# Will this change to a Trainium2 kernel pass its check?

The kernel runs 3 model parts in a row (internlm, longf, tinymoe) on the 8 cores of one Trainium2 chip. It is written with Tile and Bass and kept as a source tree under src/, which a build step joins into one file. The check builds it, runs it in the instruction-level simulator with the race detector on, and compares the outputs with a reference. The source before the change passes.

## The change

~~~diff
--- a/src/internlm/output.py
+++ b/src/internlm/output.py
@@ -5,20 +5,21 @@
 from src.common.types import CORES, ENGINE, F32, P
 from src.internlm.config import FAR_COLUMNS, OWN, QUERIES, READ, ROWS, SPOT, TILES
 HALVES = rows.columns(0, READ, READ // 2)
-def near_part(k, link, plan, i, engines=("act", "dve")):
-    part = plan.near_part.take()
+def near_part(k, plan, i, engines=("act", "dve")):
+    part = plan.shares[i] = plan.near_part.take()
     for columns, engine in zip(HALVES, engines):
         bank = (k.parts if i else k.far).take("share", [P, READ // 2], F32)
         chain(k.nc, bank[:], [(plan.mixed[i][:, g, :], plan.w_near[:, g, columns]) for g in range(QUERIES)])
         copy(k.nc, engine, part[:, columns], bank[:])
-    rows.scatter(link, plan.near_parts[i][:], part[:])
+def send_part(link, plan, i):
+    rows.scatter(link, plan.near_parts[i][:], plan.shares[i][:])
 def own_rows(plan, i):
     return plan.y_rows[(i - 1) * SPOT : (i - 1) * SPOT + ROWS, :] if i else plan.y_first[:]
 def sum_rows(k, plan, i):
     out, spot = own_rows(plan, i), slice((i - 1) * SPOT, (i - 1) * SPOT + ROWS) if i else slice(0, ROWS)
     mine = k.consts.ident[: OWN + ROWS, i * ROWS : (i + 1) * ROWS]
     for columns, engine in zip(HALVES, ("act", "dve")):
-        bank = k.flips.take("sums", [P, READ // 2], F32)[spot, :]
+        bank = (k.flips if i else k.lone).take("sums", [P, READ // 2], F32)[spot, :]
         chain(k.nc, bank, [(mine, plan.x_rows[:, columns]), (k.consts.owners(), plan.near_parts[i][:, columns])])
         copy(k.nc, engine, out[:, columns], bank)
 def near_sum(k, link, plan, i):
--- a/src/internlm/plan.py
+++ b/src/internlm/plan.py
@@ -64,7 +64,7 @@
         self.small = s.ring("small", [P, 4, QUERIES], F32, 4, "attn1")
         self.mix = k.area(X_OWN, Y_ALL).ring("mix", [P, QUERIES, P], BF16, TILES, "attn1-attn2")
         self.scaled, self.flipped, self.projected, self.raws, self.heads = {}, {}, {}, {}, {}
-        self.scores, self.scored, self.weighted, self.mixed, self.far_sums = {}, {}, {}, {}, {}
+        self.scores, self.scored, self.weighted, self.mixed, self.shares, self.far_sums = {}, {}, {}, {}, {}, {}
     def angles_of(self, i):
         part = next(n for n, tiles in enumerate(ANGLE_PARTS) if i in tiles)
         return [t[:, i - ANGLE_PARTS[part][0], :] for t in self.angles[part]]
--- a/src/schedule.py
+++ b/src/schedule.py
@@ -84,7 +84,8 @@
             "flip_weights": lambda i, *engines: attention1.flip_weights(k, p, i, engines or ("dve", "act")),
             "score": lambda i: attention1.score_heads(k, p, i),
             "mix": lambda i: attention1.mix_values(k, p, i),
-            "near_part": lambda i, *engines: output1.near_part(k, self.link, p, i, engines or ("act", "dve")),
+            "near_part": lambda i, *engines: output1.near_part(k, p, i, engines or ("act", "dve")),
+            "send_part": lambda i: output1.send_part(self.link, p, i),
             "near_sum": lambda i: output1.near_sum(k, self.link, p, i),
             "heads": lambda i: output1.gather_heads(self.link, p, i),
             "far_out": lambda i: output1.project_far(k, p, i),
--- a/src/score.py
+++ b/src/score.py
@@ -30,6 +30,7 @@
 end_weights = step("end_weights")
 mix = step("mix")
 near_part = step("near_part")
+send_part = step("send_part")
 near_sum = step("near_sum")
 heads = step("heads")
 far_out = step("far_out")
@@ -77,37 +78,39 @@
 load_lift = step("load_lift")
 load_lower = step("load_lower")
 INTERNLM = (
-    spread_gain(), wake(20), scale(0), flip(0), stats(0), load_w_o(), load_biases(), load_rows(), load_lift(1, 0),
+    spread_gain(), wake(20), scale(0), flip(0), stats(0), load_w_o(), load_biases(), load_rows(),
     kv(0, 0), scale(1), flip(1), stats(1), kv(0, 1), raise_key(), turn_key(), scale(2), load_heads(), load_far(),
     kv(1, 0), kv(1, 1), flip_key(), flip(2), stats(2), q(1, 0), q(1, 1), scale(3), raise_heads(1), turn(1), kv(2, 0),
     flip(3), stats(3), kv(2, 1), flip_heads(1), q(2, 0), score(1), begin_weights(1), q(2, 1), raise_heads(2), end_weights(1), turn(2),
-    kv(3, 0), late_consts(), kv(3, 1), flip_weights(1), scale(4), q(3, 0), flip_heads(2), mix(1), q(3, 1), raise_heads(3),
-    score(2), begin_weights(2), turn(3), near_part(1, "act", "act"), square(4, 0), flip(4), flip_heads(3), end_weights(2), score(3),
-    near_consts(), flip_weights(2, "act", "act"), begin_weights(3), kv(4, 0), mix(2), kv(4, 1), end_weights(3), flip_weights(3), near_part(2),
-    square(4, 1), add_squares(4), mix(3), q(4, 0), near_part(3), q(4, 1), raise_heads(4), turn(4),
+    kv(3, 0), late_consts(), kv(3, 1), flip_weights(1), scale(4), q(3, 0), flip_heads(2), mix(1), heads(1), q(3, 1), raise_heads(3),
+    score(2), begin_weights(2), turn(3), near_part(1, "act", "act"), send_part(1), square(4, 0), flip(4), flip_heads(3), end_weights(2),
+    score(3), near_consts(), flip_weights(2, "act", "act"), begin_weights(3), kv(4, 0), mix(2), heads(2), kv(4, 1), end_weights(3),
+    flip_weights(3), near_part(2), send_part(2), square(4, 1), add_squares(4), mix(3), q(4, 0), near_part(3), send_part(3), q(4, 1),
+    raise_heads(4), turn(4),
 )
 CROSSING = (
-    near_sum(1), wake(10), near_sum(2), wake(10), near_sum(3), wake(10), mark_sent(1), load_lift(1, 1, after=1), load_lift(0, 1),
-    flip2(0), project2(0), flip2(1), project2(1), wake(4), flip2(2), project2(2, 1, 2), mark(2), hold_sends(2), heads(1),
+    near_sum(1), wake(10), near_sum(2), wake(10), near_sum(3), wake(10),
+    flip2(0), project2(0), flip2(1), project2(1), wake(4), flip2(2), mark(1), hold_sends(1), heads(3), load_lift(1, 0, after=1),
+    project2(2, 1, 2),
 )
 LONGF = (
-    near_attend(0), near_attend(1), near(0), wake(16), near_attend(2), near_attend(3), heads(2), mark_sent(3),
-    load_lift(0, 0, after=3), load_lower(0), load_small(),
+    near_attend(0), near_attend(1), near(0), wake(16), near_attend(2), near_attend(3), mark_sent(2),
+    load_lift(1, 1, after=2), load_lift(0), load_small(),
     flip_heads(4), score(4), project2(2, 0), q(0, 0), begin_weights(4), q(0, 1), raise_query(), flip_rows(),
-    near(1), far_out(1), near(2), near(3), far_copy(1), near(4), wake(8), near(5), near(6), heads(3),
+    near(1), far_out(1), near(2), near(3), far_copy(1), near(4), wake(8), near(5), near(6), mark_sent(3), load_lower(0, after=3),
     end_weights(4), far_out(2), far_copy(2), flip_weights(4), wake(8), mix(4),
-    near(7), near_part(4, "act", "act"), near(8), heads(4), mark_sent(4), load_lift(2, 1, after=4), load_lift(2, 0),
+    near(7), near_part(4, "act", "act"), near(8), send_part(4), mark_sent(4), load_lift(2, 1, after=4), load_lift(2, 0), heads(4),
     merge_gains(), turn_query(), far_out(3), far_copy(3), weigh2(0), flip_query(), wake(8),
 )
 TINYMOE = (
-    flip3(), keep3(), lift(0, 0), flip_weights2(0), mix2(0), weigh2(1), lift(0, 1), near_sum(4), score(0), lift(0, 2), begin_weights(0),
-    flip_weights2(1), mix2(1), lift(0, 3), end_weights(0), scales(), lift(1, 0), flip_weights(0), factors(), lift(1, 1), mix(0), heads(0),
-    gate(0), flip2(3), far_out(4), far_copy(4), project2(3), lift(1, 2), weigh2(2), lift(1, 3), weigh2(3), gate(1), flip_weights2(2),
-    flip_weights2(3), mix2(2), mix2(3), load_own(), links(0), own(0), near_part(0), load_lower(1), load_lift(3),
-    load_lower(2), far_out(0), far_copy(0), lift(2, 0), lift(2, 1),
-    spread_norm(0), spread_norm(1), first_sum(), lower(0), lift(2, 2), lift(2, 3), own(1), gate(2), lower(1), own(2), mark_sent(6),
-    load_lift(4, after=6), load_lower(3), load_lower(4), expert(3), own_lift(0), own_lift(1), own_lift(2),
+    flip3(), keep3(), lift(0, 0), lift(0, 1), flip_weights2(0), lift(0, 2), mix2(0), weigh2(1), lift(0, 3), near_sum(4), score(0), lift(1, 0),
+    begin_weights(0), flip_weights2(1), lift(1, 1), mix2(1), end_weights(0), scales(), lift(1, 2), flip_weights(0), factors(), lift(1, 3),
+    mix(0), heads(0), gate(0), flip2(3), lift(2, 0), gate(1), project2(3), lift(2, 1), weigh2(2), lift(2, 2), weigh2(3), lift(2, 3),
+    flip_weights2(2), far_out(4), far_copy(4), mix2(2), flip_weights2(3), mix2(3), load_own(), links(0), own(0), load_lower(1), load_lift(3),
+    load_lower(2), spread_norm(0), far_out(0), far_copy(0), near_part(0), send_part(0),
+    spread_norm(1), lower(0), gate(2), lower(1), own(1), expert(3), own(2), mark_sent(6), load_lift(4, after=6), load_lower(3), load_lower(4),
+    expert(4), own_lift(0), own_lift(1), own_lift(2), first_sum(),
     own_lower(0), own_lower(1), own_lower(2), own(3), own_lower(3), own_lower(4), own_lower(5), own(4), links(1), send_far(),
-    store_near(1, 2, 3, 4), store_far(), expert(4), own(5), lower(4), finish(0), own(6), own(7), finish(1), finish(2),
+    store_near(1, 2, 3, 4), store_far(), lower(4), own(5), finish(0), own(6), own(7), finish(1), finish(2),
 )
 
~~~

## Review

The diff reorders steps in src/score.py, splits near_part from send_part, and moves the first sums bank to k.lone. How does src/schedule.py define the steps that the change reorders or renames?

~~~text
$ cat -n src/schedule.py | sed -n '1,80p'
1	from contextlib import ExitStack
2	from src import score
3	from src.common.exchange import exchange
4	from src.common.pe import keep_warm
5	from src.common.program import Program
6	from src.common.types import ENGINE, F32, P
7	from src.internlm import attention as attention1
8	from src.internlm import loads as loads1
9	from src.internlm import output as output1
10	from src.internlm import qkv as qkv1
11	from src.internlm import tokens as tokens1
12	from src.internlm.config import TILES as TILES1
13	from src.internlm.plan import Plan as Plan1
14	from src.longf import attention as attention2
15	from src.longf import loads as loads2
16	from src.longf import near, own
17	from src.longf import params as params2
18	from src.longf import qkv as qkv2
19	from src.longf import tokens as tokens2
20	from src.longf.plan import Plan as Plan2
21	from src.tinymoe import experts as experts3
22	from src.tinymoe import loads as loads3
23	from src.tinymoe import output as output3
24	from src.tinymoe import tokens as tokens3
25	from src.tinymoe.pipeline import Pipeline
26	from src.tinymoe.plan import Plan as Plan3
27	LATER_SENDS = 9
28	class Schedule:
29	    def __init__(self, k):
30	        self.k = k
31	        self.one, self.two, self.three = Plan1(k), Plan2(k), Plan3(k)
32	        self.links = ExitStack()
33	        self.link = self.mark = None
34	        self.steps = self.internlm() | self.longf() | self.tinymoe()
35	    def connect(self, outs, sends, stream=None, spare=0):
36	        self.links.close()
37	        self.link = self.links.enter_context(exchange(self.k.tc, outs, sends, stream, spare))
38	    def play(self, steps):
39	        for step in steps:
40	            self.mark = step.after
41	            self.steps[step.name](*step.numbers)
42	    def load(self, loads):
43	        self.k.stream.load(loads, self.mark)
44	    def begin(self):
45	        self.load(loads1.first_loads(self.k, self.one))
46	        self.core, self.pool_core = self.k.nc.sync.partition_id(), self.k.nc.gpsimd.partition_id()
47	        one, two = self.one, self.two
48	        near = [t for i in range(1, TILES1) for t in (one.near_parts[i], one.y_near[i])]
49	        arrivals = (*near, *one.mix_all, two.near_mix_all, two.near_parts, two.near_out_rows)
50	        self.connect([t[:] for t in arrivals], len(arrivals), spare=LATER_SENDS)
51	    def internlm(self):
52	        k, p = self.k, self.one
53	        def kv(i, c):
54	            if c == 0:
55	                qkv1.open_bank(k, p, i)
56	            qkv1.project(k, p, i, c, (1, 2), c == 0, (i, c) == (0, 1))
57	        def q(i, c):
58	            if (i, c) == (0, 0):
59	                qkv1.open_bank(k, p, i)
60	            qkv1.project(k, p, i, c, (0,), (i, c) == (0, 0), c == 1)
61	        return {
62	            "load_w_o": lambda: self.load(loads1.output_loads(k, p, self.core)),
63	            "load_far": lambda: self.load(loads1.far_loads(k, p, self.pool_core)),
64	            "stats": lambda i: tokens1.statistics(k, p, i, self.pool_core),
65	            "square": lambda i, half: tokens1.square_half(k, p, i, half),
66	            "add_squares": lambda i: tokens1.add_squares(k, p, i, self.pool_core),
67	            "flip": lambda i: tokens1.flip_tokens(k, p, i),
68	            "spread_gain": lambda: tokens1.spread_gain(k, p),
69	            "scale": lambda i: tokens1.scale_tokens(k, p, i),
70	            "kv": kv,
71	            "q": q,
72	            "raise_heads": lambda i: qkv1.scale_heads(k, p, i),
73	            "raise_key": lambda: qkv1.scale_heads(k, p, 0, qkv1.KEY),
74	            "raise_query": lambda: qkv1.scale_heads(k, p, 0, qkv1.QUERY),
75	            "turn": lambda i: qkv1.turn_heads(k, p, i),
76	            "turn_key": lambda: qkv1.turn_heads(k, p, 0, qkv1.KEY),
77	            "turn_query": lambda: qkv1.turn_heads(k, p, 0, qkv1.QUERY),
78	            "flip_key": lambda: qkv1.flip_heads(k, p, 0, qkv1.KEY),
79	            "flip_query": lambda: qkv1.flip_heads(k, p, 0, qkv1.QUERY),
80	            "flip_heads": lambda i: qkv1.flip_heads(k, p, i),
~~~

The rest of src/schedule.py is needed as well. What do lines 80 to 159 say about the step table and the first sum?

~~~text
$ cat -n src/schedule.py | sed -n '80,159p'
80	            "flip_heads": lambda i: qkv1.flip_heads(k, p, i),
81	            "weigh": lambda i: attention1.weigh(k, p, i),
82	            "begin_weights": lambda i: attention1.begin_weights(k, p, i),
83	            "end_weights": lambda i: attention1.end_weights(k, p, i),
84	            "flip_weights": lambda i, *engines: attention1.flip_weights(k, p, i, engines or ("dve", "act")),
85	            "score": lambda i: attention1.score_heads(k, p, i),
86	            "mix": lambda i: attention1.mix_values(k, p, i),
87	            "near_part": lambda i, *engines: output1.near_part(k, self.link, p, i, engines or ("act", "dve")),
88	            "near_sum": lambda i: output1.near_sum(k, self.link, p, i),
89	            "heads": lambda i: output1.gather_heads(self.link, p, i),
90	            "far_out": lambda i: output1.project_far(k, p, i),
91	            "far_copy": lambda i: output1.copy_far(k, p, i),
92	            "first_sum": lambda: output1.sum_rows(k, p, 0),
93	            "send_far": lambda: output1.send_far(self.link, p),
94	            "store_near": lambda *tiles: output1.store_near(k, p, tiles),
95	            "store_far": lambda: output1.store_far(k, self.link, p),
96	        }
97	    def longf(self):
98	        k, p = self.k, self.two
99	        def own_links():
100	            self.connect([t[:] for t in (p.mix_all, p.midT_all, *p.parts, self.one.near_parts[0])], 5, "own")
101	        def last_links():
102	            arrivals = (p.midT_all[:], self.three.parts[:], self.three.y_all[:], self.one.far[:, :, :], self.one.first[:, :, :])
103	            self.connect(arrivals, 4, "last")
104	        group = attention2.near_group()
105	        tile = attention2.tile_group
106	        near_steps = (
107	            lambda: near.begin_projection(k, p, self.one),
108	            lambda: near.end_projection(k, p),
109	            lambda: near.norm_mid(k, p),
110	            lambda: near.flip_mid(k, p),
111	            lambda: near.lift(k, p),
112	            lambda: near.begin_lower(k, p),
113	            lambda: near.lower(k, self.link, p),
114	            lambda: near.sum_parts(k, p),
115	            lambda: near.norm_sums(k, self.link, p),
116	        )
117	        near_attention = (
118	            lambda: attention2.score_heads(k, p, group),
119	            lambda: attention2.soften(k, p, group),
120	            lambda: attention2.flip_weights(k, p, group),
121	            lambda: (attention2.mix_values(k, p, group, p.near_mix[:]), attention2.gather_near(self.link, p)),
122	        )
123	        own_steps = (
124	            lambda: attention2.scatter_own(self.link, p),
125	            lambda: own.project(k, p),
126	            lambda: own.gather_mid(k, self.link, p),
127	            lambda: own.scatter_parts(self.link, p, 0),
128	            lambda: own.scatter_parts(self.link, p, 1),
129	            lambda: own.add(k, p),
130	            lambda: own.finish(k, p),
131	            lambda: own.send(self.link, p),
132	        )
133	        return {
134	            "mark": lambda n: k.marks.pass_by(k.nc.tensor, n),
135	            "mark_sent": lambda n: k.marks.pass_by(k.nc.gpsimd, n),
136	            "hold_sends": lambda n: k.marks.hold_sends(n),
137	            "late_consts": lambda: k.consts.late(),
138	            "wake": lambda n: keep_warm(k.nc, k.flips.take("warm", [P, P], F32)[:], k.consts.ident[:], n),
139	            "warm": lambda n, bank=0: keep_warm(k.nc, k.arena.psum("warm", [P, 512], F32, bank)[:], p.w_o[:, 0, 0:512], 2 * n),
140	            "near_consts": lambda: near.constants(k, p),
141	            "flip_rows": lambda: params2.flip_rows(k, p),
142	            "spread_norm": lambda n: own.spread_norm(k, p, n),
143	            "flip2": lambda j: tokens2.flip_tokens(k, p, self.one, j),
144	            "project2": lambda j, *parts: qkv2.project(k, p, j, *parts or (qkv2.KEY, qkv2.QUERY, qkv2.VALUE)),
145	            "links": lambda n: (own_links, last_links)[n](),
146	            "load_heads": lambda: self.load(loads2.head_loads(k, p, self.pool_core)),
147	            "load_biases": lambda: self.load(loads2.bias_loads(k, p, self.core)),
148	            "load_rows": lambda: self.load(loads2.row_loads(k, p)),
149	            "load_own": lambda: loads2.load_own_rows(k, p, self.one),
150	            "weigh2": lambda j: attention2.weigh(k, p, tile(j)),
151	            "flip_weights2": lambda j: attention2.flip_weights(k, p, tile(j)),
152	            "mix2": lambda j: attention2.mix_values(k, p, tile(j), attention2.owned(p, j)),
153	            "near_attend": lambda n: near_attention[n](),
154	            "near": lambda n: near_steps[n](),
155	            "own": lambda n: own_steps[n](),
156	            "own_lift": lambda f: own.lift(k, p, f),
157	            "own_lower": lambda s: own.lower(k, p, s),
158	        }
159	    def tinymoe(self):
~~~

In src/schedule.py first_sum calls sum_rows with 0. What do the last lines say about the tinymoe loads and the playing order?

~~~text
$ cat -n src/schedule.py | sed -n '159,205p'
159	    def tinymoe(self):
160	        k, p = self.k, self.three
161	        sums, hidden = {}, {}
162	        def lift(x, *quarters):
163	            for quarter in quarters or range(4):
164	                experts3.lift(k, p, x, quarter, sums.setdefault(x, []))
165	        def gate(x):
166	            hidden[x] = experts3.gate(k, p, x, sums[x])
167	        pipeline = Pipeline(k.tc)
168	        def step(x):
169	            hidden[x] = pipeline.step(k, p, x, hidden[x - 1], self.sums)
170	        def lower(x):
171	            if x == 0:
172	                self.sums = experts3.output_banks(k)
173	            experts3.lower(k, p, x, hidden[x], self.sums)
174	        last_steps = (
175	            lambda: (output3.partial(k, p, self.sums), output3.scatter(self.link, p)),
176	            lambda: output3.finish(k, self.link, p),
177	            lambda: self.link.collect(
178	                [self.two.landed, p.landed],
179	                lambda: (own.store_output(k, self.two), output3.store(k, p)),
180	                ENGINE.SP,
181	                ENGINE.Activation,
182	            ),
183	        )
184	        return {
185	            "load_small": lambda: self.load(loads3.small_loads(k, p)),
186	            "load_lift": lambda x, *which: self.load(loads3.lift_loads(k, p, x, which or (0, 1))),
187	            "load_lower": lambda x: self.load(loads3.lower_loads(k, p, x)),
188	            "merge_gains": lambda: tokens3.merge_gains(k, p, self.two),
189	            "flip3": lambda: tokens3.flip_tokens(k, p, self.two),
190	            "keep3": lambda: tokens3.keep_tokens(k, p, self.two),
191	            "scales": lambda: tokens3.scales(k, p),
192	            "factors": lambda: tokens3.factors(k, p),
193	            "lift": lift,
194	            "gate": gate,
195	            "lower": lower,
196	            "expert": step,
197	            "finish": lambda n: last_steps[n](),
198	        }
199	def run(tc, ins, outs, stack):
200	    with tc.manual_schedule():
201	        s = Schedule(Program(tc, ins, outs, stack))
202	        s.begin()
203	        for steps in (score.INTERNLM, score.CROSSING, score.LONGF, score.TINYMOE):
204	            s.play(steps)
205	        s.links.close()
~~~

Lines 168 to 173 of src/schedule.py show that expert(x) runs pipeline.step with hidden[x - 1] and that lower(0) opens the output banks. The change draws a bank from k.lone for the first sum. Where does src/common/program.py place lone, flips, parts and far?

~~~text
$ cat -n src/common/program.py | sed -n '1,29p'
1	from src.common.arena import END, SMALL, Area, Arena, Banks
2	from src.common.consts import Consts
3	from src.common.order import Marks
4	from src.common.stream import Stream
5	CONSTANTS_END = SMALL + 1376
6	class Program:
7	    def __init__(self, tc, ins, outs, stack):
8	        self.tc, self.nc, self.ins, self.outs = tc, tc.nc, ins, outs
9	        self.arena = Arena(tc, stack)
10	        self.consts = Consts(self.nc, Area(self.arena, SMALL, CONSTANTS_END))
11	        self.marks = Marks(tc)
12	        self.stream = Stream(tc, self.marks)
13	        self.flips = Banks(self.arena, [0, 1])
14	        self.spread = Banks(self.arena, [2, 3, 4, 5])
15	        self.pairs = Banks(self.arena, [2, 3])
16	        self.wide = Banks(self.arena, [4, 5, 0, 1], width=2)
17	        self.turns = Banks(self.arena, [5, 4])
18	        self.mixes = Banks(self.arena, [5])
19	        self.heads = Banks(self.arena, [7, 6])
20	        self.parts = Banks(self.arena, [4, 5])
21	        self.far = Banks(self.arena, [6, 7])
22	        self.near = Banks(self.arena, [2, 3])
23	        self.scores = Banks(self.arena, [4, 5, 0, 1, 0, 1, 0, 1, 0, 1])
24	        self.sums = Banks(self.arena, [6, 7])
25	        self.lifts = Banks(self.arena, [2, 3, 4, 5])
26	        self.lone = Banks(self.arena, [0])
27	        self.own = Banks(self.arena, [0, 4, 5])
28	    def area(self, start=CONSTANTS_END, end=END):
29	        return Area(self.arena, start, end)
~~~

How does src/common/arena.py check the clash of two tiles, by phase names or by real program order, and how do rings and PSUM banks come about?

~~~text
$ cat -n src/common/arena.py | sed -n '1,64p'
1	from math import prod
2	from src.common.types import BYTES
3	SLOT = 36_864
4	A, B, C, D = (n * SLOT for n in range(4))
5	SMALL = 4 * SLOT
6	END = 212_800
7	BANK = 2048
8	PHASES = ("load", "attn1", "proj1", "attn2", "crit2", "ffn2", "moe", "moe2", "out")
9	def size_of(shape, dtype):
10	    return -(-prod(shape[1:]) * BYTES[dtype] // 32) * 32
11	class Arena:
12	    def __init__(self, tc, stack):
13	        self.pool = stack.enter_context(tc.sbuf_pool(name="arena", bufs=1))
14	        self.banks = stack.enter_context(tc.psum_pool(name="banks", bufs=1))
15	        self.spots = []
16	        self.count = 0
17	    def fresh(self, name):
18	        self.count += 1
19	        return f"{name}_{self.count}"
20	    def claim(self, name, at, size, life):
21	        first, last = (PHASES.index(x) for x in (life.split("-") * 2)[:2])
22	        assert at % 32 == 0 and at + size <= END, (name, at, size)
23	        for other, lo, hi, since, until in self.spots:
24	            clash = at < hi and lo < at + size and first <= until and since <= last
25	            assert not clash, f"{name} and {other} share bytes"
26	        self.spots.append((name, at, at + size, first, last))
27	    def put(self, name, shape, dtype, at):
28	        label = self.fresh(name)
29	        return self.pool.tile(list(shape), dtype, name=label, tag=label, offset=at)
30	    def sbuf(self, name, shape, dtype, at, life):
31	        self.claim(name, at, size_of(shape, dtype), life)
32	        return self.put(name, shape, dtype, at)
33	    def psum(self, name, shape, dtype, bank):
34	        assert bank + -(-prod(shape[1:]) * BYTES[dtype] // BANK) <= 8, name
35	        label = self.fresh(name)
36	        return self.banks.tile(list(shape), dtype, name=label, tag=label, offset=bank * BANK)
37	class Area:
38	    def __init__(self, arena, start, end):
39	        self.arena, self.at, self.end = arena, start, end
40	    def _room(self, name, shape, dtype, count=1):
41	        at = self.at
42	        self.at += size_of(shape, dtype) * count
43	        assert self.at <= self.end, f"{name} ends at {self.at}, past {self.end}"
44	        return at
45	    def take(self, name, shape, dtype, life):
46	        return self.arena.sbuf(name, shape, dtype, self._room(name, shape, dtype), life)
47	    def ring(self, name, shape, dtype, count, life):
48	        return Ring(self.arena, name, shape, dtype, self._room(name, shape, dtype, count), count, life)
49	class Banks:
50	    def __init__(self, arena, banks, width=1):
51	        self.arena, self.places, self.turn = arena, banks[::width], 0
52	    def take(self, name, shape, dtype):
53	        bank = self.places[self.turn % len(self.places)]
54	        self.turn += 1
55	        return self.arena.psum(name, shape, dtype, bank)
56	class Ring:
57	    def __init__(self, arena, name, shape, dtype, at, count, life):
58	        self.arena, self.name, self.shape, self.dtype, self.at, self.count, self.turn = arena, name, list(shape), dtype, at, count, 0
59	        self.size = size_of(shape, dtype)
60	        arena.claim(name, at, self.size * count, life)
61	    def take(self):
62	        at = self.at + self.size * (self.turn % self.count)
63	        self.turn += 1
64	        return self.arena.put(self.name, self.shape, self.dtype, at)
~~~

How many lift banks does each expert in src/tinymoe/experts.py hold, and until which step?

~~~text
$ cat -n src/tinymoe/experts.py | sed -n '1,42p'
1	from src.common.pe import chain
2	from src.common.types import ALU, F32, FN, P
3	from src.tinymoe.config import BANK_COLUMNS, EXPERTS, HIDDEN_STEPS, SOURCE_WIDTH, STEPS, TOKENS, WIDTH
4	from src.tinymoe.tokens import ORDER
5	def lift_banks(k, count=2):
6	    return [k.lifts.take("lift", [P, HIDDEN_STEPS, TOKENS], F32) for _ in range(count)]
7	def lift_matrix(k, plan, w, bank, steps):
8	    for f in steps:
9	        last = chain(k.nc, bank[:, f, :], [(w[:, s, f * P : (f + 1) * P], plan.hT[:, s, :]) for s in ORDER])
10	    return last
11	def lift(k, plan, x, quarter, sums):
12	    which, half = divmod(quarter, 2)
13	    if half == 0:
14	        sums += lift_banks(k, 1)
15	    lift_matrix(k, plan, (plan.gate, plan.up)[which][x], sums[which], (2 * half, 2 * half + 1))
16	def gate(k, plan, x, sums):
17	    nc = k.nc
18	    gated, lifted, hidden = plan.gated.take(), plan.lifted.take(), plan.hidden.take()
19	    wide = [P, HIDDEN_STEPS, TOKENS]
20	    nc.vector.tensor_tensor(gated[:], sums[0][:], plan.root[:].unsqueeze(1).to_broadcast(wide), ALU.mult)
21	    nc.scalar.activation(gated[:], gated[:], FN.Silu)
22	    nc.vector.tensor_tensor(lifted[:], sums[1][:], plan.factor[:, x, :].unsqueeze(1).to_broadcast(wide), ALU.mult)
23	    nc.vector.tensor_tensor(hidden[:], gated[:], lifted[:], ALU.mult)
24	    return hidden
25	def lower(k, plan, x, hidden, sums):
26	    if x == EXPERTS - 1:
27	        for c, bank in enumerate(sums):
28	            residual(k, plan, c, bank)
29	    for c, bank in enumerate(sums):
30	        for f in range(HIDDEN_STEPS):
31	            columns = plan.down[x][:, f, c * BANK_COLUMNS : (c + 1) * BANK_COLUMNS]
32	            first, last = (x, f) == (0, 0), (x, f) == (EXPERTS - 1, HIDDEN_STEPS - 1)
33	            end = k.nc.tensor.matmul(bank[:], lhsT=hidden[:, f, :], rhs=columns, start=first, stop=last, skip_group_check=True)
34	    return end
35	def residual(k, plan, c, bank):
36	    for at in range(0, BANK_COLUMNS, 2 * P):
37	        s = (c * BANK_COLUMNS + at) // (2 * P) % (SOURCE_WIDTH // (2 * P))
38	        for b in range(2):
39	            out = bank[:, at + b : at + 2 * P : 2]
40	            k.nc.tensor.matmul(out, lhsT=plan.yT[:, 2 * s + b, :], rhs=k.consts.eighth[:], start=False, stop=False, skip_group_check=True)
41	def output_banks(k):
42	    return [k.arena.psum("down3", [TOKENS, BANK_COLUMNS], F32, bank) for bank in (1, 6, 7)][: WIDTH // BANK_COLUMNS]
~~~

src/tinymoe/experts.py lines 11 to 15 take one lift bank at quarters 0 and 2, and gate reads both. The change puts lift(1, 0) between score(0) and begin_weights(0): on which of banks 4 and 5 does src/internlm/attention.py put score(0), and who reads it last?

~~~text
$ cat -n src/internlm/attention.py | sed -n '1,42p'
1	from src.common.evac import copy
2	from src.common.pe import chain, flip
3	from src.common.softmax import exponents, normalize
4	from src.common.types import BF16, F32, P
5	from src.internlm.config import HEAD, QUERIES, SCALE, TILES
6	BANK_TILES = 4
7	LATER = (0, TILES - 1)
8	def score(k, plan, i, g):
9	    ring = (k.pairs if i else k.parts) if i < BANK_TILES else k.wide
10	    out = ring.take("score", [P, i + 1, P], F32)
11	    query, keys = plan.qkT[:, i, g, :], plan.qkT[:, :, QUERIES, :]
12	    for first in range(0, i + 1, BANK_TILES):
13	        last = min(first + BANK_TILES, i + 1)
14	        k.nc.tensor.matmul(out[:, first:last, :], lhsT=query, rhs=keys[:, first:last, :], start=True, stop=last <= i)
15	    chain(k.nc, out[:, i, :], [(k.consts.ident[:], k.consts.upto[:])], start=False)
16	    return out
17	def score_heads(k, plan, i):
18	    plan.scores[i] = [score(k, plan, i, g)[:].rearrange("t j r -> t (j r)") for g in range(QUERIES)]
19	def begin_weights(k, plan, i):
20	    tiles = plan.weighted[i] = [plan.weights.take() for _ in range(QUERIES)]
21	    flat = [t[:].rearrange("t j r -> t (j r)")[:, : (i + 1) * P] for t in tiles]
22	    plan.scored[i] = flat, plan.small.take()[:]
23	    exponents(k.nc, flat, plan.scores[i], SCALE, plan.scored[i][1])
24	def end_weights(k, plan, i):
25	    normalize(k.nc, *plan.scored[i])
26	def weigh(k, plan, i):
27	    score_heads(k, plan, i)
28	    begin_weights(k, plan, i)
29	    end_weights(k, plan, i)
30	def flip_weights(k, plan, i, engines=("dve", "act")):
31	    count = i + 1
32	    turned = plan.weightsT.take()
33	    for g, engine in enumerate(engines):
34	        bank = (k.flips if i in LATER else k.turns).take("turn", [P, count, P], BF16)
35	        flip(k.nc, bank, [plan.weighted[i][g][:, j, :] for j in range(count)], k.consts.ident)
36	        copy(k.nc, engine, turned[:, :count, g, :], bank[:])
37	    plan.weighted[i] = turned
38	def mix_values(k, plan, i):
39	    out = (k.sums if i in LATER else k.mixes).take("mix", [HEAD, QUERIES, P], F32)
40	    chain(k.nc, out[:], [(plan.v[:, j, :], plan.weighted[i][:, j]) for j in range(i + 1)])
41	    plan.mixed[i] = plan.mix.take()
42	    copy(k.nc, "act", plan.mixed[i][:], out[:])
~~~

src/internlm/attention.py lines 9 and 10 take score(0) from parts, banks 4 and 5, and begin_weights(0) reads the tiles at line 23, so lift(1, 0) may land on a live score tile. Does docs/ describe the release of a pool tile, the tag and offset arguments, and the refusal of a read after release?

~~~text
$ grep -rnE '[Rr]eleas|offset=|same (tag|slot|offset)|deadlock' docs
(library or docs, not printed)
~~~

The docs grep pointed to docs/trainium-docs/programming-models/02-tile.md lines 48 to 61 on overlapping offsets and line 246 on generated releases. What happens to a read of the older tile after the newer tile's first write?

~~~text
$ cat -n docs/trainium-docs/programming-models/02-tile.md | sed -n '46,68p'
(library or docs, not printed)
~~~

The Tile page says of tiles placed with offset= that the first write on shared bytes waits for the last use of tiles written earlier; so lift(1, 0) on bank 4 likely waits for the ACT exponents of begin_weights(0). Open is that lift(1, 0) stands before the release of bank 4 by begin_weights(0). How does the Manual schedule section, from line 182 on, treat a write traced ahead of the last use of the older tile?

~~~text
$ cat -n docs/trainium-docs/programming-models/02-tile.md | sed -n '182,212p'
(library or docs, not printed)
~~~

Lines 184 to 206 of the Tile page keep the written order of each listed engine (of all, if none is listed) inside the region, and name as one case of a deadlock at the compile an instruction whose pool slot is freed by nothing but a later instruction of its own engine. Bank 0 is still open: which steps in src/longf/own.py hold lone and own tiles around first_sum, and who reads them?

~~~text
$ cat -n src/longf/own.py | sed -n '1,71p'
1	from src.common.evac import copy
2	from src.common.norms import add_parts, scale_and_shift, standardize_pairs
3	from src.common.pe import chain, cut, flip
4	from src.common.types import ALU, BF16, CORES, F32, FN, P
5	from src.longf.config import EPS, HALF, HIDDEN_STEPS, NORMS, OWN, ROW_DOWN, ROW_NORMS, ROW_O, ROWS, ROWS_A_TILE, STEPS, TILES, TOKENS, WORKERS
6	from src.longf.params import norm_of, up_bias
7	BLOCKS = HALF // P
8	LAST = ("g_m", "b_m")
9	def project(k, plan):
10	    out = k.lone.take("out2", [P, HALF], F32)
11	    k.nc.tensor.matmul(out[:], lhsT=k.consts.ident[:], rhs=plan.x_own[:], start=True, stop=False, skip_group_check=True)
12	    pairs = [(k.consts.row(ROW_O, ROWS, OWN), plan.rows[:]), *((plan.mix_all[:, r, :], plan.w_o[:, r, :]) for r in range(WORKERS))]
13	    for n, (lhsT, w) in enumerate(pairs):
14	        for h in range(2):
15	            columns, last = w[:, h * HALF : (h + 1) * HALF], n == len(pairs) - 1
16	            k.nc.tensor.matmul(out[h * OWN : (h + 1) * OWN, :], lhsT=lhsT, rhs=columns, start=False, stop=last, skip_group_check=True)
17	    standardize_pairs(k.nc, plan.wide[:], out[:], EPS, plan.scratch.take(), k.consts.half[:])
18	def gather_mid(k, link, plan):
19	    bank = k.lone.take("flip", [P, BLOCKS, P], BF16)
20	    flip(k.nc, bank, cut(plan.wide[:]), k.consts.ident)
21	    for s in range(STEPS):
22	        h, b = divmod(s, BLOCKS)
23	        gain, bias = norm_of(plan, "a", s)
24	        scale_and_shift(k.nc, ("dve", "act")[h], plan.midT[:, s, :], bank[:, b, h * OWN : (h + 1) * OWN], gain, bias)
25	    link.gather(plan.midT_all[:], plan.midT[:], "R p s t -> S p R s t")
26	    k.nc.vector.tensor_single_scalar(plan.eighth[:], plan.params[:, 0:STEPS, ROW_DOWN], 1.0 / CORES, ALU.mult)
27	def spread_norm(k, plan, n):
28	    out = k.sums.take("spread", [P, HALF], F32)
29	    for h in range(2):
30	        row = k.consts.row(ROW_NORMS + NORMS.index(LAST[n]), ROWS, OWN)
31	        chain(k.nc, out[h * OWN : (h + 1) * OWN, :], [(row, plan.rows[:, h * HALF : (h + 1) * HALF])])
32	    copy(k.nc, "act", plan.norms[:, n, :], out[:])
33	def lift(k, plan, f):
34	    bank = k.own.take("hidden2", [P, TOKENS], F32)
35	    chain(k.nc, bank[:], [(plan.w_up[:, s, f * P : (f + 1) * P], plan.midT_all[:, :, s, :]) for s in range(STEPS)])
36	    k.nc.scalar.activation(plan.hidden[:, f, :], bank[:], FN.Gelu_apprx_tanh, bias=up_bias(plan, f))
37	def lower(k, plan, s):
38	    bank = k.own.take("down2", [P, TOKENS], F32)
39	    chain(k.nc, bank[:], [(plan.w_down[:, f, s * P : (s + 1) * P], plan.hidden[:, f, :]) for f in range(HIDDEN_STEPS)])
40	    sums, bias = bank[:].rearrange("p (r t) -> p r t", t=OWN), plan.eighth[:, s : s + 1]
41	    part = plan.part[s // BLOCKS][:, :, s % BLOCKS, :]
42	    if s % 2:
43	        k.nc.scalar.activation(part, sums, FN.Identity, bias=bias)
44	    else:
45	        k.nc.vector.tensor_scalar_add(part, sums, bias)
46	def scatter_parts(link, plan, h):
47	    link.scatter(plan.parts[h][:], plan.part[h][:].rearrange("p r s t -> p r (s t)"), "R p S c -> S p R c")
48	def add(k, plan):
49	    for h in range(2):
50	        out = plan.total[:, h * BLOCKS : (h + 1) * BLOCKS, :].rearrange("p s t -> p (s t)")
51	        add_parts(k.nc, out, plan.parts[h][:])
52	def finish(k, plan):
53	    bank = k.lone.take("rows", [P, BLOCKS, P], F32)
54	    for s in range(STEPS):
55	        h, b = divmod(s, BLOCKS)
56	        pairs = [(t[:, s, :], k.consts.ident[:]) for t in (plan.midT, plan.total)]
57	        chain(k.nc, bank[h * OWN : (h + 1) * OWN, b, :], pairs)
58	    standardize_pairs(k.nc, plan.wide[:], bank[:].rearrange("p b c -> p (b c)"), EPS, plan.scratch.take(), k.consts.half[:])
59	    for out, op, n in ((plan.wide, ALU.mult, 0), (plan.y, ALU.add, 1)):
60	        k.nc.vector.tensor_tensor(out[:], plan.wide[:], plan.norms[:, n, :], op)
61	def send(link, plan):
62	    y = plan.y[:].rearrange("p (s t) -> p s t", s=STEPS)
63	    plan.landed = link.to_first([plan.midT_all[:]], [(lambda rank: plan.midT_all[:, rank], y)])
64	def store_output(k, plan):
65	    tiles = k.outs[1][:, :].rearrange("(j r t) (h c) -> h j t r c", j=TILES, t=ROWS_A_TILE, h=2)
66	    for h, queue in enumerate((k.nc.scalar, k.nc.sync)):
67	        for j in range(TILES):
68	            at = h * OWN + j * ROWS_A_TILE
69	            mine = slice(at, at + ROWS_A_TILE)
70	            queue.dma_start(out=tiles[h, j][:, 0, :], in_=plan.y[mine, :])
71	            queue.dma_start(out=tiles[h, j][:, 1:, :], in_=plan.midT_all[mine, 1:].rearrange("p r s t -> p r (s t)"))
~~~

src/longf/own.py lines 9 to 46 use lone and own tiles with ACT or DVE as their readers inside each step, so the tiles that own.py leaves on bank 0 ahead of first_sum are freed by ACT or DVE, not by a later PE instruction. Open is bank 4: which engines does exponents in src/common/softmax.py use, and does normalize read a score bank after lift(1, 0)?

~~~text
$ cat -n src/common/softmax.py | sed -n '1,18p'
1	from src.common.types import ALU, FN, FREE
2	def exponents(nc, weights, scores, scale, small):
3	    for n, score in enumerate(scores):
4	        low, bias, total = (small[:, m, n : n + 1] for m in range(3))
5	        nc.vector.reduce_max(low, score, axis=FREE, negate=True)
6	        if scale == 1.0:
7	            bias = low
8	        else:
9	            nc.vector.tensor_single_scalar(bias, low, scale, ALU.mult)
10	        nc.scalar.activation(weights[n], score, FN.Exp, bias=bias, scale=scale, accum_out=total)
11	def normalize(nc, weights, small):
12	    for n, tile in enumerate(weights):
13	        total, inverse = (small[:, m, n : n + 1] for m in (2, 3))
14	        nc.vector.reciprocal(inverse, total)
15	        nc.vector.tensor_scalar_mul(tile, tile, inverse)
16	def softmax(nc, weights, scores, scale, small):
17	    exponents(nc, weights, scores, scale, small)
18	    normalize(nc, weights, small)
~~~

src/common/softmax.py lines 5 and 10 read the scores on DVE and ACT, and normalize reads no score bank, so lift(1, 0) on bank 4 waits for engines other than its own. The descriptor reset of remote transfers stays unread. Does the changed kernel pass the check?

## Verdict

1. The change splits near_part from send_part, moves heads, weight loads, lifts, gates and marks, and puts first_sum on lone, bank 0.
2. Bank 4 weighs most: lift(1, 0) likely takes it between score(0) and begin_weights(0). The Tile page adds a wait for the last use, and its manual schedule names as one case of a deadlock a pool slot freed by nothing but a later instruction of the same engine; softmax.py lines 5 and 10 read on DVE and ACT, begin_weights(0) directly follows lift(1, 0), and what these reads need from PE is written before lift(1, 0), so PE waits without a cycle.
3. down3 holds banks 1, 6 and 7 from lower(0) (experts.py line 42). first_sum now follows lower(0); flips would touch bank 1, lone does not. Bank 0 readers in own.py are ACT or DVE.
4. Lifts and weights: lift(2, 0) follows gate(0), and each load precedes its reader.
5. Open: the reset of remote descriptors after the moved heads was not read; likely harmless. Result: passes.

Forecast: passes.

## The check

~~~text
tile_stack_internlm_longf_tinymoe.py: 40 modules, 1610 lines
Relative error of output 0 in the simulator: 3.739e-03
Relative error of output 1 in the simulator: 7.063e-03
Relative error of output 2 in the simulator: 8.013e-03
1 passed
~~~

## What the pass rests on

The run passed with relative errors of 3.739e-03, 7.063e-03 and 8.013e-03, so the forecast held. Safety rests likely on lone for first_sum, because down3 holds bank 1 while lower(4) still has to write it. Does the build refuse the kernel when first_sum takes flips again?

The choice of k.lone keeps first_sum on bank 0 while down3 is live. experts.py line 42 places down3 on banks 1, 6 and 7 from lower(0), and PE writes it again in lower(4), after first_sum. On flips, the two halves take banks 0 and 1, so one half lands on bank 1. Its first PE write then needs the release of down3, which needs the PE matmuls of lower(4) written later on the same engine. The Tile scheduler should find this cycle and stop the build.

~~~diff
--- a/src/internlm/output.py
+++ b/src/internlm/output.py
@@ -19,7 +19,7 @@
     out, spot = own_rows(plan, i), slice((i - 1) * SPOT, (i - 1) * SPOT + ROWS) if i else slice(0, ROWS)
     mine = k.consts.ident[: OWN + ROWS, i * ROWS : (i + 1) * ROWS]
     for columns, engine in zip(HALVES, ("act", "dve")):
-        bank = (k.flips if i else k.lone).take("sums", [P, READ // 2], F32)[spot, :]
+        bank = k.flips.take("sums", [P, READ // 2], F32)[spot, :]
         chain(k.nc, bank, [(mine, plan.x_rows[:, columns]), (k.consts.owners(), plan.near_parts[i][:, columns])])
         copy(k.nc, engine, out[:, columns], bank)
 def near_sum(k, link, plan, i):
~~~

Deadlock at the build: the scheduler reports a PE matmul of first_sum waiting for the slot of a down3 tile on bank 1, which lower(4) later on PE still needs.

~~~text
tile_stack_internlm_longf_tinymoe.py: 40 modules, 1610 lines
E   concourse.bass_interp.DeadlockException: Deadlock detected!
E   Tile sums_386_2662 (needed by I-2663, InstMatmult from src/common/pe.py:6) is waiting for a slot of tag 'sums_386' (without tag= or offset=, a tile's tag is its name) of pool 'banks' (bufs=1); live tiles on the bytes of that tag's free slots: down3_363_2272.
E   If tiles on the same bytes must be live at the same time, give one of them other bytes, for example with offset= or a larger ring window.
Core 0 deadlocked waiting for tile slot sums_386_2662 (space=PSUM, bytes=262144, tag=Some("sums_386_banks_100")) in I-2663
(cores stuck: [0]; every core's waits and its program are in check.log)
1 failed
~~~

## Why

In the changed score, first_sum stands between lower(0), which opens the down3 tiles, and lower(4), which still writes them on PE. src/tinymoe/experts.py line 42 puts down3 on banks 1, 6 and 7. The two halves of first_sum take banks 0 and 1 from flips, but bank 0 twice from lone. With lone in src/internlm/output.py the kernel passed. With flips put back and nothing else altered, Tile's scheduler stopped the build with a deadlock: a sums tile waited for bytes on which down3_363_2272 was live. This pair isolates the bank choice; the moved lifts, loads, heads and marks passed together, and no run separates them.

To carry away: first_sum on flips held where it preceded lower(0), failed where it stood between lower(0) and lower(4), and held there on lone.

Read before the verdict: src/schedule.py:1-80, src/schedule.py:80-159, src/schedule.py:159-205, src/common/program.py:1-29, src/common/arena.py:1-64, src/tinymoe/experts.py:1-42, src/internlm/attention.py:1-42, docs/trainium-docs/programming-models/02-tile.md:46-68, docs/trainium-docs/programming-models/02-tile.md:182-212, src/longf/own.py:1-71, src/common/softmax.py:1-18.
